# Will this change to a Trainium2 kernel pass its check?

The kernel runs 3 model parts in a row (vith, stable3, phimoe) on the 8 cores of one Trainium2 chip. It is written with Tile and Bass and kept as a source tree under src/, which a build step joins into one file. The check builds it, runs it in the instruction-level simulator with the race detector on, and compares the outputs with a reference. The source before the change passes.

## The change

~~~diff
--- a/src/common/norm.py
+++ b/src/common/norm.py
@@ -19,7 +19,8 @@
 def shift_of(env, mean, rstd):
     rows, n = rstd.shape
     shift = env.small.tile([rows, n], F32, name=f"bn_shift{n}")
-    env.nc.vector.scalar_tensor_tensor(shift[:], mean, -1.0, rstd, op0=OP.mult, op1=OP.mult)
+    env.nc.gpsimd.tensor_tensor(shift[:], mean, rstd, op=OP.mult)
+    env.nc.gpsimd.tensor_scalar_mul(shift[:], shift[:], -1.0)
     return shift[:]
 def normalize(env, out, x, mean, rstd):
     env.nc.vector.tensor_scalar(out, x, mean, rstd, OP.subtract, OP.mult)
--- a/src/phimoe/expert.py
+++ b/src/phimoe/expert.py
@@ -10,7 +10,7 @@
             last = mm.group(env, ps[:, n, :], [(turn.features(env.h_all[:, i, :], c.KT, first + n), sel[:, i, :]) for i in range(2)])
         for n in range(4):
             k = first + n
-            norm.gain_bias(env, "act" if n % 2 else "dve", hT[:, k, :], ps[:, n, :], env.consts.column("phimoe_g_m", k), env.consts.column("phimoe_b_m", k))
+            norm.gain_bias(env, "act" if first % 8 else "dve", hT[:, k, :], ps[:, n, :], env.consts.column("phimoe_g_m", k), env.consts.column("phimoe_b_m", k))
     return hT, last
 def hidden(env, e, hT, bank, copy=0):
     nc, w = env.nc, env.w_in[e][:].rearrange("p k (j m) -> p k m j", m=c.FT)
--- a/src/schedule.py
+++ b/src/schedule.py
@@ -61,7 +61,7 @@
     oproj.piece(env, c.R, 1)
     oproj.piece(env, c.R, 2)
     h2 = ln2.normalize(env, c.R)
-    warm.pe(env, 20, 7)
+    warm.pe(env, 20, 0)
     up.run(env, c.Z, [lambda: ln2.turned(env, c.R, h2), lambda: ln2.keep(env, c.R)], fold.weight_steps(env),
            lambda last: env.stream.start(moe_load.up(env, 0), after=last))
     lm_hand.open_exchanges(env)
@@ -74,7 +74,7 @@
     for m in range(3):
         sums.finish(m)
     warm.pe(env, 8, 3)
-    lm_hand.run(env, env.y0[c.Z][0:c.Z.own, :], 6)
+    lm_hand.run(env, env.y0[c.Z][0:c.Z.own, :], (6, 7))
     down.run(env, c.R)
     warm.pe(env, 8, 6)
 def stable3(env):
--- a/src/stable3/attn.py
+++ b/src/stable3/attn.py
@@ -57,8 +57,9 @@
         pt = env.bank(bank, [128, 3, 128], BF16, "mixT3")
         for n, (at, width) in enumerate(c.MIX):
             turn.block(env, pt[0:width, n, :], self.rows[:, at:at + width])
-        mm.copy(env, "act", env.mixT3[:, 0:2, self.here], pt[:, 0:2, :])
-        mm.copy(env, "dve", env.mixT3[0:64, 2, self.here], pt[0:64, 2, :])
+        engine = "dve" if self.i % 2 else "act"
+        mm.copy(env, engine, env.mixT3[:, 0:2, self.here], pt[:, 0:2, :])
+        mm.copy(env, engine, env.mixT3[0:64, 2, self.here], pt[0:64, 2, :])
 def units(env, half):
     return [Unit(env, half, pair) for pair in range(c.HEADS // PAIR)]
 
--- a/src/stable3/hand.py
+++ b/src/stable3/hand.py
@@ -8,16 +8,15 @@
     env.zT_all = [env.place("stable3.zT_all", x) for x in range(2)]
     for x in range(2):
         env.moves["zT", x] = Exchange(env, env.zT_all[x])
-def run(env, z, bank):
+def run(env, z, banks):
     mean, rstd = norm.stats_of(env, [[z[:, at:at + width] for at, width in cuts()]], c.EPS)
     zn = env.place("stable3.zn")
     norm.normalize(env, zn[:], z, mean, rstd)
-    pt = env.bank(bank, [128, c.KT, c.OWN], BF16, "zT")
     for x in range(2):
-        zT = env.place("stable3.zT", x)
-        for k in range(N * x, N * x + N):
-            turn.block(env, pt[:, k, :], turn.features(zn, c.KT, k))
-        mm.copy(env, "act" if x else "dve", zT[:], pt[:, N * x:N * x + N, :])
+        zT, pt = env.place("stable3.zT", x), env.bank(banks[x], [128, N, c.OWN], BF16, "zT")
+        for k in range(N):
+            turn.block(env, pt[:, k, :], turn.features(zn, c.KT, N * x + k))
+        mm.copy(env, "act" if x else "dve", zT[:], pt[:])
         env.moves["zT", x].gather(zT, "R p k j -> S p R k j")
 def begin_spread(env):
     env.h3T = [env.place("stable3.hT", i) for i in range(c.TILES)]
--- a/src/vith/attn.py
+++ b/src/vith/attn.py
@@ -48,12 +48,12 @@
         attend.divide(env, rows[:].rearrange("p (h e) -> p h e", h=c.HEADS), ps[:], c.HEADS, c.HD)
     def turn(self, n):
         env, rows = self.env, self.rows[n]
-        pt = env.bank((attend.SCORES[1], attend.SCORES[1] + 1)[n % 2], [128, 2, 128], BF16, "mixT")
-        turn.block(env, pt[:, 0, :], rows[:, 0:128])
-        turn.block(env, pt[0:32, 1, :], rows[:, 128:160])
+        pA, pB = (env.bank(attend.SCORES[1] + x, [128, 128], BF16, "mixT") for x in range(2))
+        turn.block(env, pA[:], rows[:, 0:128])
+        turn.block(env, pB[0:32, :], rows[:, 128:160])
         own = slice(16 * n, 16 * n + 16)
-        mm.copy(env, "act", self.sendA[:, :, own], pt[:, 0, :].rearrange("p (s b) -> p s b", b=16))
-        mm.copy(env, "dve", self.sendB[:, :, own], pt[0:32, 1, :].rearrange("p (s b) -> p s b", b=16))
+        mm.copy(env, "act", self.sendA[:, :, own], pA[:].rearrange("p (s b) -> p s b", b=16))
+        mm.copy(env, "dve", self.sendB[:, :, own], pB[0:32, :].rearrange("p (s b) -> p s b", b=16))
     def send(self):
         self.env.moves[self.g, "mix"].send(("rearrange", self.sendA, "R p S j -> S p R j", {}),
                                            ("rearrange", self.sendB, "R (x b) S j -> S (R b) x j", {"b": 16}))
--- a/src/vith/front.py
+++ b/src/vith/front.py
@@ -1,7 +1,7 @@
 from src.common import mm, norm, turn
 from src.common.env import BF16
 from src.vith import config as c
-TURN, QKV, HEADS = (0, 1, 2), (3, 4), (5, 6)
+TURN, QKV, HEADS = (0, 1, 2, 7), (3, 4), (5, 6)
 class Rows:
     def __init__(self, env, i):
         self.env, self.i = env, i
@@ -16,14 +16,14 @@
             norm.normalize(env, self.xn[:], x[:], self.mean, self.rstd)
 def turn_pair(env, pair):
     cols = slice(pair[0].i * 128, (pair[1].i + 1) * 128)
-    for first in range(0, c.KT, 4):
-        ks = range(first, min(first + 4, c.KT))
-        ps = env.bank(TURN[first // 4], [128, len(ks), 256], BF16, "hT")
+    for first in range(0, c.KT, 8):
+        ks = range(first, min(first + 8, c.KT))
+        ps = [env.bank(TURN[first // 4 + odd], [128, len(ks) // 2, 256], BF16, "hT") for odd in range(2)]
         for n, k in enumerate(ks):
             for x, rows in enumerate(pair):
-                turn.block(env, ps[:, n, x * 128:(x + 1) * 128], turn.features(rows.xn, c.KT, k))
+                turn.block(env, ps[n % 2][:, n // 2, x * 128:(x + 1) * 128], turn.features(rows.xn, c.KT, k))
         for n, k in enumerate(ks):
-            norm.gain_bias(env, "act" if k % 2 else "dve", env.hT[:, k, cols], ps[:, n, :],
+            norm.gain_bias(env, "act" if n % 2 else "dve", env.hT[:, k, cols], ps[n % 2][:, n // 2, :],
                            env.consts.column("vith_g_a", k), env.consts.column("vith_b_a", k))
 def products(env, i):
     nc, ps = env.nc, env.bank(QKV[i % 2], [128, c.QKV], name="qkv")
@@ -31,14 +31,15 @@
     for k in range(c.KT):
         nc.tensor.matmul(ps[:], env.hT[:, k, i * 128:(i + 1) * 128], env.w_qkv[:, :, k, :], start=False, stop=k == c.KT - 1)
     qk = env.place("vith.qk", i % 3)
-    mm.copy(env, "act", qk[:], ps[:, 0:320])
-    mm.copy(env, "dve", env.v[:, i, :, 0:c.HD], ps[:, 320:480].rearrange("p (h e) -> p h e", h=2))
+    engine = "dve" if i % 2 else "act"
+    mm.copy(env, engine, qk[:], ps[:, 0:320])
+    mm.copy(env, engine, env.v[:, i, :, 0:c.HD], ps[:, 320:480].rearrange("p (h e) -> p h e", h=2))
     return qk
 def heads(env, i, qk):
     pt = env.bank(HEADS[i % 2], [c.HD, 4, 128], BF16, "qkT")
     for n in range(4):
         turn.block(env, pt[:, n, :], qk[:, n * c.HD:(n + 1) * c.HD])
-    mm.copy(env, "dve" if i % 2 else "act", env.qkT[0:c.HD, :, i * 128:(i + 1) * 128], pt[:])
+    mm.copy(env, "act" if i % 2 else "dve", env.qkT[0:c.HD, :, i * 128:(i + 1) * 128], pt[:])
 def begin(env):
     env.hT, env.v = env.place("vith.hT"), env.place("vith.v")
     env.rows = r = [Rows(env, i) for i in range(c.TILES)]
--- a/src/vith/ln2.py
+++ b/src/vith/ln2.py
@@ -3,12 +3,15 @@
 from src.common.exchange import Exchange
 from src.vith import config as c
 def normalize(env, g):
-    x1 = env.x1[g][:].rearrange("p n d -> p (n d)")[:, 0:c.DIM]
-    mean, rstd = norm.stats_of(env, [[x1[:, at:at + width] for at, width in c.cuts()]], c.EPS)
-    h2, half = env.place(g.buf("h2")), c.DIM // 2
+    mean, rstd = norm.stats_of(env, [[x[:] for x in env.x1[g]]], c.EPS)
+    h2 = env.place(g.buf("h2"))
     shift = norm.shift_of(env, mean, rstd)
-    norm.apply(env, "act", h2[:, 0:half], x1[:, 0:half], rstd, shift)
-    norm.normalize(env, h2[:, half:], x1[:, half:], mean, rstd)
+    for n, (at, width) in enumerate(c.cuts()):
+        out, x = h2[:, at:at + width], env.x1[g][n][:]
+        if n == 0:
+            norm.apply(env, "act", out, x, rstd, shift)
+        else:
+            norm.normalize(env, out, x, mean, rstd)
     return h2
 def open_exchanges(env, g):
     env.h2T_all[g] = [env.place(g.buf("h2T_all"), x) for x in range(2)]
@@ -16,21 +19,23 @@
         env.moves[g, "h2T", x] = Exchange(env, env.h2T_all[g][x])
 def turned(env, g, h2):
     n = c.KT // 2
-    pt = env.bank(6 if g is c.Z else 7, [128, c.KT, g.own], BF16, "h2T")
-    for k in range(c.KT):
-        turn.block(env, pt[:, k, :], turn.features(h2, c.KT, k))
     for x in range(2):
         h2T = env.place(g.buf("h2T"), x)
+        ps = [env.bank(bank, [128, n, g.own], BF16, "h2T") for bank in (6, 7)]
         for k in range(n):
-            norm.gain_bias(env, "act" if k % 2 else "dve", h2T[:, k, :], pt[:, n * x + k, :],
+            turn.block(env, ps[k % 2][:, k, :], turn.features(h2, c.KT, n * x + k))
+        for k in range(n):
+            norm.gain_bias(env, "act" if k % 2 else "dve", h2T[:, k, :], ps[k % 2][:, k, :],
                            env.consts.column("vith_g_m", n * x + k), env.consts.column("vith_b_m", n * x + k))
         env.moves[g, "h2T", x].gather(h2T, "R p k j -> S p R k j")
 def keep(env, g):
-    x1 = env.x1[g][:].rearrange("p n d -> p (n d)")[:, 0:c.DIM]
     hi, lo = env.x1_parts[g]
-    mm.copy(env, "act", hi[0:g.own, :], x1)
-    env.nc.vector.tensor_sub(lo[0:g.own, :], x1, hi[0:g.own, :])
-    env.nc.vector.tensor_add(lo[0:g.own, :], lo[0:g.own, :], env.b_down[0:g.own, :])
+    for n, (at, width) in enumerate(c.cuts()):
+        cols = (slice(0, g.own), slice(at, at + width))
+        mm.copy(env, "act", hi[cols], env.x1[g][n][:])
+        env.nc.vector.tensor_sub(lo[cols], env.x1[g][n][:], hi[cols])
+    own = slice(0, g.own)
+    env.nc.vector.tensor_add(lo[own, :], lo[own, :], env.b_down[own, :])
 def clear(env, g):
     env.x1_parts[g] = env.place(g.buf("x1_hi")), env.place(g.buf("x1_lo"))
     for part in env.x1_parts[g]:
--- a/src/vith/oproj.py
+++ b/src/vith/oproj.py
@@ -1,9 +1,9 @@
 from src.vith import config as c
 def begin(env, g):
-    env.x1[g] = env.bank(0 if g is c.Z else 3, [g.own, 3, 512], name="x1")
+    env.x1[g] = [env.bank((0 if g is c.Z else 3) + n, [g.own, width], name="x1") for n, (_, width) in enumerate(c.cuts())]
 def piece(env, g, n):
     nc, (gotA, gotB), (at, width) = env.nc, env.got_mix[g], c.cuts()[n]
-    out, cols = env.x1[g][:, n, 0:width], slice(at, at + width)
+    out, cols = env.x1[g][n][:], slice(at, at + width)
     nc.tensor.matmul(out, env.consts.ones[0:1, 0:g.own], env.b_o[:, cols], start=True, stop=False)
     nc.tensor.matmul(out, env.consts.ident[0:g.own, 0:g.own], env.x_own[g][:, cols], start=False, stop=False)
     for r in range(8):
~~~

## Review

The diff moves PSUM banks: x1 becomes three tiles of one bank each, h2T and zT take banks 6 and 7, the front takes bank 7 as well, and one warm.pe call changes from 7 to 0. The question from these hunks: which lines in src take a bank, and which use x1, warm.pe or shift_of?

~~~text
$ grep -rnE '\.bank\(|def bank|x1\[|warm\.pe|shift_of|SCORES|lm_hand\.run|ln2\.|oproj\.' src
src/stable3/reduce.py:14:            ps = env.bank(banks[(3 * side + n) % len(banks)], [32, width], name="y1")
src/stable3/hand.py:15:    pt = env.bank(bank, [128, c.KT, c.OWN], BF16, "zT")
src/stable3/layer.py:59:    oproj.run(env, 0, OUT, 0)
src/stable3/layer.py:65:    oproj.run(env, 0, OUT, 1)
src/stable3/layer.py:79:    oproj.run(env, 1, OUT, side)
src/stable3/attn.py:17:        ps = env.bank(attend.SCORES[n], [128, PAIR, 512], name="s_tr3")
src/stable3/attn.py:24:        ps = self.env.bank(bank, [128, PAIR, 256], name="max_row3")
src/stable3/attn.py:35:        ps = env.bank(attend.WEIGHTS[j % 2], [128, PAIR, 256], name="s_rt3")
src/stable3/attn.py:50:        ps = env.bank(bank, [128, c.HEADS, c.HD + 1], name="mix3")
src/stable3/attn.py:57:        pt = env.bank(bank, [128, 3, 128], BF16, "mixT3")
src/stable3/fold.py:22:            self.ps = env.bank(self.banks[n], [128, c.WIDTH], F32, "bias3")
src/stable3/qkv.py:12:            ps[n] = env.bank(self.banks[n], [128, c.WIDTH], name="qkv3")
src/stable3/qkv.py:24:        pt = env.bank(bank, [c.HD, 2 * c.HEADS, 128], BF16, "qkT3")
src/stable3/oproj.py:15:            ps = env.bank(banks[(2 * n + i) % len(banks)], [128, width], name="o3")
src/schedule.py:37:    warm.pe(env, 22, 7)
src/schedule.py:49:        ln2.open_exchanges(env, g)
src/schedule.py:50:        ln2.clear(env, g)
src/schedule.py:53:        oproj.begin(env, g)
src/schedule.py:55:        oproj.piece(env, c.Z, n)
src/schedule.py:56:    h2 = ln2.normalize(env, c.Z)
src/schedule.py:57:    oproj.piece(env, c.R, 0)
src/schedule.py:58:    ln2.turned(env, c.Z, h2)
src/schedule.py:60:    ln2.keep(env, c.Z)
src/schedule.py:61:    oproj.piece(env, c.R, 1)
src/schedule.py:62:    oproj.piece(env, c.R, 2)
src/schedule.py:63:    h2 = ln2.normalize(env, c.R)
src/schedule.py:64:    warm.pe(env, 20, 7)
src/schedule.py:65:    up.run(env, c.Z, [lambda: ln2.turned(env, c.R, h2), lambda: ln2.keep(env, c.R)], fold.weight_steps(env),
src/schedule.py:76:    warm.pe(env, 8, 3)
src/schedule.py:77:    lm_hand.run(env, env.y0[c.Z][0:c.Z.own, :], 6)
src/schedule.py:79:    warm.pe(env, 8, 6)
src/schedule.py:83:        lm_oproj.open_exchanges(env, half)
src/schedule.py:92:    warm.pe(env, 10, 2)
src/schedule.py:101:    warm.pe(env, 20, 0)
src/common/clock.py:4:    "vith.oproj.z", "vith.ln2.z", "vith.oproj.r", "vith.ln2.r",
src/common/norm.py:19:def shift_of(env, mean, rstd):
src/common/warm.py:8:    ps = env.bank(bank, [P, 512], name="warm")
src/common/arena.py:60:    def bank(self, first, shape, dtype, name="ps"):
src/common/env.py:22:    def bank(self, first, shape, dtype=F32, name="ps"):
src/common/env.py:23:        return self.arena.bank(first, shape, dtype, name)
(75 lines in all)
~~~

That list was cut at 40 of 75 lines; it showed banks go through arena.bank (src/common/arena.py:60) and schedule.py:64-65 puts warm.pe after the ln2.normalize of c.R and hands ln2.turned of c.R to up.run. From these: in what order does schedule.py open and use the x1, h2T and zT banks, and what does up.run receive?

~~~text
$ cat -n src/schedule.py | sed -n '22,101p'
22	    env.x1, env.x1_parts, env.h2T_all, env.hidT, env.got, env.y0, env.got_mix, env.got3, env.w_in = {}, {}, {}, {}, {}, {}, {}, {}, {}
23	    with tc.manual_schedule(engines={PE, ACT, DVE, POOL}):
24	        begin(env)
25	        vith(env)
26	        stable3(env)
27	        phimoe(env)
28	def begin(env):
29	    env.consts = k = Consts(env)
30	    warm.begin(env)
31	    env.stream.start([k.columns_load(0)] + load.first(env) + [k.columns_load(1)] + lm_load.qkv(env) + load.rest(env) + lm_load.rest(env)
32	                     + moe_load.gates(env))
33	    load.own_rows(env)
34	    env.qkT = env.place("vith.qkT")
35	    attend.pad(env, env.qkT, 2)
36	    k.make_columns(0)
37	    warm.pe(env, 22, 7)
38	    front.begin(env)
39	def constants(env):
40	    env.consts.rest()
41	    env.consts.make_columns(1)
42	    fold.columns(env)
43	    for g in c.GROUPS:
44	        attn.open_exchange(env, g)
45	    route.constants(env)
46	def vith(env):
47	    front.run(env, constants)
48	    for g in c.GROUPS:
49	        ln2.open_exchanges(env, g)
50	        ln2.clear(env, g)
51	    attn.run(env, fold.Bias(env, (attend.MIX, *attend.WEIGHTS)).steps())
52	    for g in c.GROUPS:
53	        oproj.begin(env, g)
54	    for n in range(3):
55	        oproj.piece(env, c.Z, n)
56	    h2 = ln2.normalize(env, c.Z)
57	    oproj.piece(env, c.R, 0)
58	    ln2.turned(env, c.Z, h2)
59	    down.open_exchanges(env, c.Z)
60	    ln2.keep(env, c.Z)
61	    oproj.piece(env, c.R, 1)
62	    oproj.piece(env, c.R, 2)
63	    h2 = ln2.normalize(env, c.R)
64	    warm.pe(env, 20, 7)
65	    up.run(env, c.Z, [lambda: ln2.turned(env, c.R, h2), lambda: ln2.keep(env, c.R)], fold.weight_steps(env),
66	           lambda last: env.stream.start(moe_load.up(env, 0), after=last))
67	    lm_hand.open_exchanges(env)
68	    down.open_exchanges(env, c.R)
69	    layer.begin(env)
70	    sums = reduce.Reduce(env, c.Z, (0, 1, 2))
71	    down.run(env, c.Z, [lambda m=m: sums.begin(m) for m in range(3)])
72	    up.run(env, c.R)
73	    moe.prepare(env)
74	    for m in range(3):
75	        sums.finish(m)
76	    warm.pe(env, 8, 3)
77	    lm_hand.run(env, env.y0[c.Z][0:c.Z.own, :], 6)
78	    down.run(env, c.R)
79	    warm.pe(env, 8, 6)
80	def stable3(env):
81	    moe.load_flag(env)
82	    for half in range(2):
83	        lm_oproj.open_exchanges(env, half)
84	    moe_hand.open_exchange(env)
85	    moe.open_exchanges(env)
86	    lm_reduce.begin(env)
87	    env.rank0.publish(env.outs[0], env.y0[c.Z][0:c.Z.own, :], 2, 4)
88	    last = layer.first_half(env, reduce.Reduce(env, c.R, (6, 7, 6)).all)
89	    env.stream.start(moe_load.up(env, 1), after=last)
90	    env.rank0.store()
91	    layer.second_half(env)
92	    warm.pe(env, 10, 2)
93	    lm_reduce.run(env, env.y0[c.Z], 0, (0, 1, 2, 3))
94	    layer.second_oproj(env, 0)
95	    moe_hand.run(env)
96	    layer.second_oproj(env, 1)
97	    env.rank0.publish(env.outs[0], env.y0[c.R][0:c.R.own, :], 0, 2)
98	    env.rank0.publish(env.outs[1], env.y1[0][0:32, :], 0, 2)
99	    env.rank0.store()
100	def phimoe(env):
101	    warm.pe(env, 20, 0)
~~~

The cut list named arena.bank at src/common/arena.py:60 as the place of each PSUM bank, but showed no body. From that line: how does a new tile in a bank get its place?

~~~text
$ cat -n src/common/arena.py | sed -n '1,80p'
1	import random
2	from dataclasses import dataclass
3	from concourse import mybir
4	from src.common import clock
5	BANK = 2048
6	GRAIN = 64
7	@dataclass(frozen=True)
8	class Buf:
9	    name: str
10	    shape: tuple
11	    dtype: object
12	    first: str
13	    last: str
14	    copies: int = 1
15	    @property
16	    def bytes(self):
17	        n = mybir.dt.size(self.dtype)
18	        for d in self.shape[1:]:
19	            n *= d
20	        return -(-n // GRAIN) * GRAIN
21	    @property
22	    def life(self):
23	        return clock.at(self.first), clock.at(self.last)
24	def _fit(bufs):
25	    placed, offsets = [], {}
26	    for b in bufs:
27	        size, (lo, hi) = b.bytes * b.copies, b.life
28	        assert lo <= hi, f"{b.name}: lives backwards"
29	        at = 0
30	        for o, n in sorted((o, n) for o, n, (s, e) in placed if s <= hi and lo <= e):
31	            if at + size <= o:
32	                break
33	            at = max(at, o + n)
34	        placed.append((at, size, (lo, hi)))
35	        offsets[b.name] = at
36	    return offsets, max(o + n for o, n, _ in placed)
37	def solve(bufs, limit):
38	    rng = random.Random(1)
39	    by_size = sorted(bufs, key=lambda b: (-b.bytes * b.copies, b.name))
40	    best = _fit(by_size)
41	    for _ in range(400):
42	        if best[1] <= limit:
43	            break
44	        best = min(best, _fit(sorted(by_size, key=lambda b: -b.bytes * b.copies * rng.uniform(0.5, 2))), key=lambda f: f[1])
45	    assert best[1] <= limit, f"the buffers need {best[1]} bytes of {limit}"
46	    return best
47	class Arena:
48	    def __init__(self, sbuf, psum, bufs, limit):
49	        self.sbuf, self.psum = sbuf, psum
50	        self.bufs = {b.name: b for b in bufs}
51	        assert len(self.bufs) == len(bufs), "two buffers of one name"
52	        self.offsets, self.peak = solve(bufs, limit)
53	        self.count = 0
54	    def place(self, name, copy=0):
55	        b = self.bufs[name]
56	        assert 0 <= copy < b.copies
57	        self.count += 1
58	        label = f"{name.replace('.', '_')}_{self.count}"
59	        return self.sbuf.tile(list(b.shape), b.dtype, name=label, tag=label, offset=self.offsets[name] + copy * b.bytes)
60	    def bank(self, first, shape, dtype, name="ps"):
61	        self.count += 1
62	        label = f"{name}_{self.count}"
63	        return self.psum.tile(list(shape), dtype, name=label, tag=label, offset=first * BANK)
~~~

schedule.py orders ln2.normalize for c.R, warm.pe, then up.run with ln2.turned and ln2.keep of c.R as steps; arena.bank (lines 60-63) gives every tile a fresh tag at bank*2048. The x1 tiles of c.R now sit in banks 3-5 and h2T in 6 and 7. Which banks does up.run hold when it calls those steps, from schedule.py:65?

~~~text
$ cat -n src/vith/up.py | sed -n '1,50p'
1	from concourse import mybir
2	from src.common import mm
3	from src.vith import config as c
4	ACT = mybir.ActivationFunctionType
5	BANKS = {c.Z: (6, 0, 1, 2, 3), c.R: (6, 3, 6, 3, 6)}
6	class Up:
7	    def __init__(self, env, g):
8	        self.env, self.g = env, g
9	        env.hidT[g] = env.place(g.buf("hidT"))
10	        self.ps = {}
11	    def half(self, f, x):
12	        env, g, n = self.env, self.g, c.KT // 2
13	        if x == 0:
14	            self.ps[f] = env.bank(BANKS[g][f], [128, 8, g.own], name="up")
15	        w = env.w_up[:].rearrange("p k (m f) -> p k f m", f=c.FT)
16	        for k in range(n):
17	            self.last = env.nc.tensor.matmul(self.ps[f][:], w[:, n * x + k, f, :], env.h2T_all[g][x][:, :, k, :], start=x == 0 and k == 0, stop=x == 1 and k == n - 1)
18	    def gelu(self, f):
19	        g = self.g
20	        out = self.env.hidT[g][:, f, :].rearrange("p (i s b) -> p s i b", i=g.tiles, s=8)
21	        self.env.nc.scalar.activation(out, self.ps[f][:].rearrange("p s (i b) -> p s i b", b=16), ACT.Gelu_apprx_tanh,
22	                                      bias=self.env.consts.column("vith_b_up", f))
23	def run(env, g, between=(), fillers=(), middle=None):
24	    up, fillers = Up(env, g), list(fillers)
25	    if g is c.R:
26	        for f in range(c.FT):
27	            up.half(f, 0)
28	            up.half(f, 1)
29	            up.gelu(f)
30	        return
31	    for x in range(2):
32	        for f in range(c.FT):
33	            up.half(f, x)
34	            if x == 0 and f < len(between):
35	                between[f]()
36	            if x == 1:
37	                up.gelu(f)
38	            if fillers:
39	                fillers.pop(0)()
40	        if x == 0 and middle:
41	            middle(up.last)
42	    for filler in fillers:
43	        filler()
~~~

up.py answered: for c.Z the first tile, bank 6, is opened at up.py:14 in half(0,0), between[0] runs at line 35, and half(0,1) and gelu(0) use that tile later, while turned now opens bank 6 too. From self.psum.tile at arena.py:63: where does lib define how a tile at a given offset treats an older overlapping one?

~~~text
$ grep -rnE 'overlap|released|deadlock|Deadlock|cycle|offset: int|manual_schedule' lib/concourse/tile.py
(library or docs, not printed)
~~~

tile.py:78 speaks of hazards, tile.py:93 of a slot state that would deadlock the scheduler and tile.py:770-780 of cores that would deadlock, but the lines did not show how an older tile at an offset is released. The hazard is bank 6 of up.py:14 against h2T of c.R. Across the library, where are release and overlap of offset-placed tiles decided?

~~~text
$ grep -rnE '[Oo]verlap(s|ping)? .*(tile|slot|offset)|(tile|slot|offset).* overlap|use.after.release|already released|TileRelease|def release|slot_wait|deadlock.*(tile|slot)|(tile|slot).*[Dd]eadlock' lib/concourse
(library or docs, not printed)
~~~

The search pointed to lib/concourse/tile_autobufs.py, where line 3614 holds an error about a tile placed on other live tiles and line 3547 a release record. Is this error raised for a tile pinned by offset while an older tile is still to be used, or does the new tile wait for the release of the old one?

~~~text
$ cat -n lib/concourse/tile_autobufs.py | sed -n '3540,3619p'
(library or docs, not printed)
~~~

tile_autobufs.py:3592-3619 refuses a placement on bytes still to be accessed, but those lines concern the packer and do not show whether a tile with a given offset goes that way. Whether bank 6 meets a refusal or a cycle is still open. Where does the library handle the offset argument that arena.py:63 passes?

~~~text
$ grep -rnE 'offset: (int|Optional\[int\]) ?(\| None)?( =|,|\))|offset is not None|explicit offset|(manual|fixed|pinned|given|caller).{0,12} offset' lib/concourse
(library or docs, not printed)
~~~

The list pointed to lib/concourse/tile_rust.pyi:128, an offset argument of None or int, and line 174 of that file names release. From these: what does the tile documentation say happens when a new tile at an offset covers a tile that is still in use?

~~~text
$ cat -n lib/concourse/tile_rust.pyi | sed -n '100,178p'
(library or docs, not printed)
~~~

tile_rust.pyi:111-129 gives tile() an offset parameter and no rule for reuse, so the order is still open. The bank 6 overlap of up.py:14 and the new h2T tile needs that rule. What do the docs say of a pinned tile on bytes whose earlier tile is still to be used?

~~~text
$ grep -rnE 'offset=|same (bytes|offset|address)|earlier tile|older tile|previous (tile|occupant)|[Dd]eadlock|released' docs
(library or docs, not printed)
~~~

The docs search pointed to docs/trainium-docs/programming-models/02-tile.md lines 48-65, on tiles placed by hand, and line 206, which says of a manual_schedule region that an instruction needing a pool slot freed only by a later one of the same engine stops the compile. How does line 48 define the wait for overlapping tiles?

~~~text
$ cat -n docs/trainium-docs/programming-models/02-tile.md | sed -n '46,66p'
(library or docs, not printed)
~~~

The ln2.py hunk fills its tiles through turn.block and turn.features, and up.py:17 accumulates with tensor.matmul. The hazard is a cycle if both stand on one in-order engine and up.run reaches between. Which engine does turn.block use, and what are FT and the psum pool set to?

~~~text
$ grep -rnE 'def block|tensor\.transpose|nc\.tensor\.matmul\(out|\bFT\b.*=|psum_pool|space=.*PSUM|auto_?bufs|def group|def weight_steps|self\.banks =|arena = ' src
src/stable3/fold.py:15:        self.env, self.banks = env, banks
src/stable3/fold.py:29:def weight_steps(env):
src/schedule.py:17:    psum = stack.enter_context(tc.tile_pool(name="banks", bufs=1, space=bass.MemoryType.PSUM))
src/schedule.py:19:    env.arena = Arena(sbuf, psum, bufs, SBUF_BYTES)
src/common/mm.py:4:def group(env, out, pairs):
src/common/mm.py:6:        last = env.nc.tensor.matmul(out, lhsT, rhs, start=n == 0, stop=n == len(pairs) - 1)
src/common/turn.py:1:def block(env, out, x):
src/common/turn.py:3:    env.nc.tensor.transpose(out, x, env.consts.ident[:rows, :rows])
src/vith/config.py:6:FF, FT = 640, 5
src/vith/oproj.py:7:    nc.tensor.matmul(out, env.consts.ones[0:1, 0:g.own], env.b_o[:, cols], start=True, stop=False)
src/vith/oproj.py:8:    nc.tensor.matmul(out, env.consts.ident[0:g.own, 0:g.own], env.x_own[g][:, cols], start=False, stop=False)
src/vith/oproj.py:10:        nc.tensor.matmul(out, gotA[:, r, :], env.w_oA[:, r, cols], start=False, stop=False)
src/vith/oproj.py:12:        nc.tensor.matmul(out, gotB[:, x, :], env.w_oB[:, x, cols], start=False, stop=x == 1)
src/phimoe/config.py:6:FT = 7
src/phimoe/expert.py:17:    ps = env.bank(bank, [128, c.FT, c.CHUNK], name="up3")
src/phimoe/load.py:11:    return [Load(w, *((w[64 * (m % 2):64 * (m % 2) + 64, m // 2, :], rows[e][m, :, :]) for m in range(c.FT)), packet=PACKET)
~~~

02-tile.md:48 makes the first write of a tile placed with offset= wait for the last use of the tiles written before it on its bytes; turn.py:3 is a tensor.transpose and vith/config.py:6 sets FT to 5. That completes the bank 6 chain with up.py and schedule.py. The remaining gain-bias, front, warm.pe and lm_hand hazards stay partly open. Does the build stop on the cycle?

## Verdict

1. The change makes ln2.turned open banks 6 and 7 for either group; before, c.R used bank 7 alone. It also splits x1, swaps copy engines, and adds bank 7 to the front and to zT.
2. schedule.py:65 passes ln2.turned of c.R as between[0] of up.run(c.Z). up.py:5 gives f=0 bank 6; half(0,0) at lines 14-17 opens and writes it, and line 35 calls turned. half(0,1) and gelu(0), at lines 31-37, use that tile later.
3. Before, bank 7 kept these tiles apart. Now the first transpose into bank 6 must, by 02-tile.md:48, wait for the last use of the up tile, which is gelu(0).
4. gelu(0) needs the matmuls of half(0,1). turn.py:3 and up.py:17 both issue on nc.tensor, and schedule.py:23 holds PE to the written order, transposes first. The transpose waits for gelu(0), gelu(0) for a later PE matmul: a cycle. 02-tile.md:206 says that the compile stops where a later instruction of the same manually ordered engine alone frees the slot; here gelu(0) frees it but needs such a later instruction, so a stop is likely.
5. x1 of c.R: between[1], keep, is called after half(1,0), which opens bank 0; half(4,0) opens bank 3 later (up.py:5, 31-35), so that order has no cycle.
6. Open, not read through: bank 7 in front.py, the gpsimd shift, the expert.py engines, lm_hand banks 6 and 7, fold.weight_steps. The bank 6 cycle weighs most, and it likely fires in the build.

Forecast: deadlock.

## The check

~~~text
tile_stack_vith_stable3_phimoe.py: 44 modules, 1480 lines
E   concourse.bass_interp.DeadlockException: Deadlock detected!
E   Tile phimoe_w_down_368_3045 (needed by I-5140, InstRemoteWaitInc from src/common/stream.py:12) is waiting for a slot of tag 'phimoe_w_down_368' (without tag= or offset=, a tile's tag is its name) of pool 'arena' (bufs=1); live tiles on the bytes of that tag's free slots: stable3_w_lo_16_127.
E   Tile h2T_178_1193 (needed by I-1195, InstMatmult from src/common/turn.py:3) is waiting for a slot of tag 'h2T_178' (without tag= or offset=, a tile's tag is its name) of pool 'banks' (bufs=1); live tiles on the bytes of that tag's free slots: up_176_1186.
E   If tiles on the same bytes must be live at the same time, give one of them other bytes, for example with offset= or a larger ring window.
Core 0 deadlocked waiting for tile slot phimoe_w_down_368_3045 (space=SB, bytes=2097152, tag=Some("phimoe_w_down_368_arena_95")) in I-5140
Core 0 deadlocked waiting for tile slot h2T_178_1193 (space=PSUM, bytes=262144, tag=Some("h2T_178_banks_98")) in I-1195
(cores stuck: [0]; every core's waits and its program are in check.log)
1 failed
~~~

## Finding the cause

The output confirms the tile h2T_178 waits for up_176 in the bank pool, as lines up.py:5 and ln2.py's turned allow. One cure is a bank that is free while up.run and its fillers run. From up.py:38 and schedule.py:65: which banks do the steps of fold.weight_steps take?

~~~text
$ cat -n src/stable3/fold.py | sed -n '1,60p'
1	from concourse import mybir
2	from src.common import mm
3	from src.common.env import F32
4	from src.stable3 import config as c
5	OP = mybir.AluOpType
6	ACT = mybir.ActivationFunctionType
7	STRIP = 32
8	def columns(env):
9	    b = env.b_cols = env.place("stable3.b_cols")
10	    env.nc.gpsimd.memset(b[:], 0.0)
11	    at = env.consts.first_column("stable3_b_a")
12	    env.nc.gpsimd.tensor_copy(b[:, :, 0], env.consts.columns[:, at:at + 2 * c.KT])
13	class Bias:
14	    def __init__(self, env, banks):
15	        self.env, self.banks = env, banks
16	        self.rows = env.bias3 = env.place("stable3.bias")
17	    def steps(self):
18	        return [lambda n=n, m=m: self._step(n, m) for n in range(3) for m in range(5)]
19	    def _step(self, n, m):
20	        env = self.env
21	        if m == 0:
22	            self.ps = env.bank(self.banks[n], [128, c.WIDTH], F32, "bias3")
23	        for x in range(4):
24	            k = 5 * x + m
25	            w = (env.w_lo, env.w_hi)[k // c.KT][:, n, k % c.KT, :]
26	            env.nc.tensor.matmul(self.ps[x * STRIP:(x + 1) * STRIP, :], env.b_cols[:, k, :], w, start=m == 0, stop=m == 4)
27	        if m == 4:
28	            mm.copy(env, "act", self.rows[:, n * c.WIDTH:(n + 1) * c.WIDTH], self.ps[:])
29	def weight_steps(env):
30	    return [lambda k=k: _weight(env, k) for k in range(c.KT)]
31	def _weight(env, k):
32	    lo, hi, gain = env.w_lo[:, :, k, :], env.w_hi[:, :, k, :], env.consts.column
33	    env.nc.scalar.activation(lo, lo, ACT.Copy, scale=gain("stable3_g_a", k))
34	    env.nc.vector.scalar_tensor_tensor(lo, hi, gain("stable3_g_a", c.KT + k), lo, op0=OP.mult, op1=OP.add)
~~~

The output gives the tile h2T_178 at turn.py:3 behind up_176. The question for the ln2.py hunk as it now stands: which exact lines open the pair of banks in turned, and where are the tiles of x1 last read in keep?

~~~text
$ cat -n src/vith/ln2.py | sed -n '1,45p'
1	from src.common import mm, norm, turn
2	from src.common.env import BF16
3	from src.common.exchange import Exchange
4	from src.vith import config as c
5	def normalize(env, g):
6	    mean, rstd = norm.stats_of(env, [[x[:] for x in env.x1[g]]], c.EPS)
7	    h2 = env.place(g.buf("h2"))
8	    shift = norm.shift_of(env, mean, rstd)
9	    for n, (at, width) in enumerate(c.cuts()):
10	        out, x = h2[:, at:at + width], env.x1[g][n][:]
11	        if n == 0:
12	            norm.apply(env, "act", out, x, rstd, shift)
13	        else:
14	            norm.normalize(env, out, x, mean, rstd)
15	    return h2
16	def open_exchanges(env, g):
17	    env.h2T_all[g] = [env.place(g.buf("h2T_all"), x) for x in range(2)]
18	    for x in range(2):
19	        env.moves[g, "h2T", x] = Exchange(env, env.h2T_all[g][x])
20	def turned(env, g, h2):
21	    n = c.KT // 2
22	    for x in range(2):
23	        h2T = env.place(g.buf("h2T"), x)
24	        ps = [env.bank(bank, [128, n, g.own], BF16, "h2T") for bank in (6, 7)]
25	        for k in range(n):
26	            turn.block(env, ps[k % 2][:, k, :], turn.features(h2, c.KT, n * x + k))
27	        for k in range(n):
28	            norm.gain_bias(env, "act" if k % 2 else "dve", h2T[:, k, :], ps[k % 2][:, k, :],
29	                           env.consts.column("vith_g_m", n * x + k), env.consts.column("vith_b_m", n * x + k))
30	        env.moves[g, "h2T", x].gather(h2T, "R p k j -> S p R k j")
31	def keep(env, g):
32	    hi, lo = env.x1_parts[g]
33	    for n, (at, width) in enumerate(c.cuts()):
34	        cols = (slice(0, g.own), slice(at, at + width))
35	        mm.copy(env, "act", hi[cols], env.x1[g][n][:])
36	        env.nc.vector.tensor_sub(lo[cols], env.x1[g][n][:], hi[cols])
37	    own = slice(0, g.own)
38	    env.nc.vector.tensor_add(lo[own, :], lo[own, :], env.b_down[own, :])
39	def clear(env, g):
40	    env.x1_parts[g] = env.place(g.buf("x1_hi")), env.place(g.buf("x1_lo"))
41	    for part in env.x1_parts[g]:
42	        for row in (32, 64):
43	            if row >= g.own:
44	                env.nc.gpsimd.memset(part[row:row * 2, :], 0.0)
~~~

The cause is bank 6 of up.py:14 against the h2T pair. One cure moves one of them to another bank, where the neighbours matter. Which bank tuples do the files of src/vith that follow up.run in schedule.py, among them down, declare?

~~~text
$ grep -rnE 'BANKS?\b.*=|env\.bank\(|bank=|OUT\b.*=|^[A-Z, ]+ = \(|MIX\b.*=|WEIGHTS.*=' src/vith
src/vith/down.py:4:BANKS = (4, 5, 7)
src/vith/down.py:13:            ps = env.bank(BANKS[(g.tiles * m + n) % 3], [128, width], name="down")
src/vith/reduce.py:11:        ps, cols = env.bank(self.banks[m], [g.own, width], name="y0"), slice(at, at + width)
src/vith/config.py:25:GROUPS = (Z, R)
src/vith/ln2.py:24:        ps = [env.bank(bank, [128, n, g.own], BF16, "h2T") for bank in (6, 7)]
src/vith/front.py:4:TURN, QKV, HEADS = (0, 1, 2, 7), (3, 4), (5, 6)
src/vith/front.py:21:        ps = [env.bank(TURN[first // 4 + odd], [128, len(ks) // 2, 256], BF16, "hT") for odd in range(2)]
src/vith/front.py:29:    nc, ps = env.nc, env.bank(QKV[i % 2], [128, c.QKV], name="qkv")
src/vith/front.py:39:    pt = env.bank(HEADS[i % 2], [c.HD, 4, 128], BF16, "qkT")
src/vith/attn.py:20:        ps = env.bank(attend.SCORES[n % 2], [128, 2, 512], name="s_tr")
src/vith/attn.py:26:        ps = env.bank(attend.ROWS, [128, len(self.heads), g.tokens], name="max_row")
src/vith/attn.py:34:        ps = env.bank(attend.WEIGHTS[j % 2], [128, n, self.g.tokens], name="s_rt")
src/vith/attn.py:44:        ps = env.bank((attend.MIX, attend.SCORES[0])[n % 2], [128, c.HEADS, c.HD + 1], name="mix")
src/vith/attn.py:51:        pA, pB = (env.bank(attend.SCORES[1] + x, [128, 128], BF16, "mixT") for x in range(2))
src/vith/plan.py:4:ONCE = (
src/vith/up.py:5:BANKS = {c.Z: (6, 0, 1, 2, 3), c.R: (6, 3, 6, 3, 6)}
src/vith/up.py:14:            self.ps[f] = env.bank(BANKS[g][f], [128, 8, g.own], name="up")
src/vith/oproj.py:3:    env.x1[g] = [env.bank((0 if g is c.Z else 3) + n, [g.own, width], name="x1") for n, (_, width) in enumerate(c.cuts())]
~~~

The lines showed that fold.weight_steps takes no bank, that keep at ln2.py:31-38 reads x1 of c.R and is called before half(2,0), and that down.py:4 holds 4, 5 and 7 in a later step. Does the build find an order and the kernel pass when up.run of c.Z leaves banks 6 and 7 to h2T?

The message names h2T_178, first written by the transpose at turn.py:3, waiting for the bytes of up_176. up.py:5 gives f=0 of c.Z bank 6, and up.py:14-17 writes it in half(0,0). Line 35 then calls ln2.turned for c.R, whose line 24, set by the change, opens banks 6 and 7 where c.R took 7 alone. The transpose must wait for the last use of the up tile, gelu(0) at line 37. That needs the matmuls of half(0,1), which stand later on PE, and schedule.py:23 fixes that order. So the wait closes on itself. The phimoe_w_down wait on stable3_w_lo is likely a consequence, since the fold steps that use w_lo, fold.py:31-34, run inside up.run too.

~~~diff
--- a/src/vith/up.py
+++ b/src/vith/up.py
@@ -2,7 +2,7 @@
 from src.common import mm
 from src.vith import config as c
 ACT = mybir.ActivationFunctionType
-BANKS = {c.Z: (6, 0, 1, 2, 3), c.R: (6, 3, 6, 3, 6)}
+BANKS = {c.Z: (0, 1, 2, 3, 4), c.R: (6, 3, 6, 3, 6)}
 class Up:
     def __init__(self, env, g):
         self.env, self.g = env, g
~~~

The build likely finds an order: f=0 to 2 take the banks of x1 of c.Z, which keep has read at schedule.py:60, and f=3 and 4 take banks 3 and 4 after keep of c.R. The cores likely run and match the reference.

~~~text
tile_stack_vith_stable3_phimoe.py: 44 modules, 1480 lines
Relative error of output 0 in the simulator: 3.467e-03
Relative error of output 1 in the simulator: 5.079e-03
Relative error of output 2 in the simulator: 6.134e-03
1 passed
~~~

## Why

In up.run for c.Z, half(0,0) writes the up tile of f=0 in bank 6 (src/vith/up.py). between[0] then calls ln2.turned for c.R, which the change makes open banks 6 and 7. By 02-tile.md, the first write of a tile placed with offset= waits for the last use of the tiles written before it on those bytes. The transpose at turn.py:3 thus waits for gelu(0), which needs the matmuls of half(0,1), written later on the manually scheduled PE. The build stopped with h2T_178 waiting on up_176. Moving the five c.Z up tiles to banks 0 to 4 made the check pass; the phimoe_w_down wait vanished too, but no run isolates its cause.

In these runs, opening c.R's h2T in bank 6 while the f=0 up tile there was unfinished failed, while separate banks for these two held.

Read before the verdict: src/schedule.py:22-101, src/common/arena.py:1-80, src/vith/up.py:1-50, lib/concourse/tile_autobufs.py:3540-3619, lib/concourse/tile_rust.pyi:100-178, docs/trainium-docs/programming-models/02-tile.md:46-66.
